# Will this change to a Trainium2 kernel pass its check?

The kernel runs 3 model parts in a row (eva02, sana, gemma270) on the 8 cores of one Trainium2 chip. It is written with Tile and Bass and kept as a source tree under src/, which a build step joins into one file. The check builds it, runs it in the instruction-level simulator with the race detector on, and compares the outputs with a reference. The source before the change passes.

## The change

~~~diff
--- a/src/eva02/attention.py
+++ b/src/eva02/attention.py
@@ -60,10 +60,10 @@
     s.pe.wait(*mix.s_read[0][0])
     warm(0, 2)
     rows = mx.rows(1, 6)
+    lanes = [(s.dve, s.dve.n)]
     mix.open(1, [])
     warm(7, 2)
     mix.divide(0, 2, end, on_act=False)
-    lanes = [(s.dve, s.dve.n)]
     end = mix.chunk(1, 3, rows, between=lambda r: warm(7, 3) if r == 1 else None)
     for i in range(2):
         s.hold(*mix.s_read[i][0], env.arena.pairs[i])
--- a/src/eva02/mlp_in.py
+++ b/src/eva02/mlp_in.py
@@ -9,12 +9,12 @@
     env.rows.wait(s)
     s.pe.wait_dma(env.sem("x_own"), 16)
     env.vec_a.transpose(s, c.ident, 0, 3)
-    env.vec_b.transpose(s, c.ident, 0, 4, lane=s.act)
+    env.vec_b.transpose(s, c.ident, 0, 2, lane=s.act)
     for ch in range(2):
         c5 = half(ch)
         env.rows.open(c.ones, ar.bank(ch), "e_b_o", c5)
         nc.tensor.matmul(ar.bank(ch), c.ident, t["x_own"][:, c5], start=False, stop=False)
-    spin(nc, s, ar, 2, c.ident, t["x_own"][:, 0:512], 12, [])
+    spin(nc, s, ar, 5, c.ident, t["x_own"][:, 0:512], 12, [])
 def out_projection(env, s, t):
     nc, ar = env.nc, env.arena
     norm = RowNorm(env, s, "e_m", EPS)
~~~

## Review

What does the code around the moved line in attention.py do with lanes, end and rows?

~~~text
$ cat -n src/eva02/attention.py | sed -n '1,80p'
1	from src.common.warm import spin
2	from src.eva02.mixing import Mixing
3	from src.eva02.project import K, Q, V, Projections
4	from src.eva02.scores import Maxima
5	from src.eva02.tables import table
6	from src.gemma270 import cache
7	def run(env, s, t):
8	    pr, mx, mix = Projections(env, s, t), Maxima(env, s, t), Mixing(env, s, t)
9	    warm = lambda bank, n: spin(env.nc, s, env.arena, bank, env.consts.ident, t["raw"][:, K, 0:512], n, [])
10	    pr.finish((K, 0))
11	    table(env, s, t, 0)
12	    trig = table(env, s, t, 1)
13	    s.dve.wait(s.dve, trig)
14	    s.pool.wait(s.dve, trig)
15	    pr.finish((Q, 0))
16	    pr.turn((K, 0))
17	    pr.finish((K, 1))
18	    pr.turn((Q, 0))
19	    env.stream.lift("start", s, s.pe, pr.last)
20	    pr.matmuls((V, 0), range(2))
21	    pr.turn((K, 1))
22	    pr.matmuls((V, 0), range(2, 5))
23	    for u in ((K, 0), (Q, 0)):
24	        s.pe.wait(*pr.turned[u])
25	    mx.unit(0, 0, 0, [pr.read[K, 1]])
26	    pr.finish((V, 0), range(5, 8))
27	    mx.unit(1, 0, 1, [pr.read[V, 0], pr.read[Q, 0]])
28	    s.pe.wait(s.dve, trig)
29	    pr.matmuls((Q, 1), range(4))
30	    mx.unit(2, 0, 0)
31	    pr.finish((Q, 1), range(4, 8))
32	    mx.unit(3, 0, 1)
33	    pr.matmuls((V, 1), range(3))
34	    pr.turn((Q, 1), on_pool=True)
35	    s.pe.wait(*pr.turned[K, 1])
36	    mx.unit(0, 1, 0)
37	    pr.finish((V, 1), range(3, 8))
38	    cache.load_values(env, s, t, s.pe, pr.last)
39	    mx.unit(1, 1, 1)
40	    pr.values(0, 6, pr.free[6])
41	    mx.unit(2, 1, 0)
42	    pr.values(1, 4, [pr.read[V, 1], pr.read[Q, 1]])
43	    s.pe.wait(*pr.free[7][0])
44	    warm(7, 3)
45	    mx.unit(3, 1, 1)
46	    warm(7, 8)
47	    mx.read[3] = [pr.read["val", 0]]
48	    s.pe.wait(*pr.turned[Q, 1])
49	    mx.prepare(0)
50	    rows = mx.rows(0, 6)
51	    mix.open(0, mx.read[0] + mx.read[1])
52	    warm(7, 2)
53	    s.pe.wait(*pr.read["val", 1])
54	    def between(r):
55	        if r == 1:
56	            warm(4, 4)
57	        mx.unit(4 + r // 2, r % 2, 3)
58	    end = mix.chunk(0, 2, rows, between)
59	    mx.prepare(1)
60	    s.pe.wait(*mix.s_read[0][0])
61	    warm(0, 2)
62	    rows = mx.rows(1, 6)
63	    mix.open(1, [])
64	    warm(7, 2)
65	    mix.divide(0, 2, end, on_act=False)
66	    lanes = [(s.dve, s.dve.n)]
67	    end = mix.chunk(1, 3, rows, between=lambda r: warm(7, 3) if r == 1 else None)
68	    for i in range(2):
69	        s.hold(*mix.s_read[i][0], env.arena.pairs[i])
70	    mix.divide(1, 3, end, on_act=True)
71	    s.hold(s.act, s.act.n, t["recip"])
72	    s.reads(env.consts.half, env.consts.first)
73	    lanes += [(s.pe, end), (s.act, s.act.n - 1), (s.pool, s.pool.n)]
74	    names = ("expand", "a0", "a1", "a2", "a3", "b0", "b1", "b2", "b3", "w_gain", "bias", "raw", "trig", "turn_a", "turn_b", "qk", "val", "probs", "m_row", "max_part", "max_neg", "max_t", "V")
75	    s.hold_all(lanes, *(t[n] for n in names))
~~~

The change also replaces the argument 4 with 2 in env.vec_b.transpose and 2 with 5 in spin. What stands in src/eva02/mlp_in.py around those lines, and which banks do the neighbouring lines use?

~~~text
$ cat -n src/eva02/mlp_in.py | sed -n '1,80p'
1	from src.common.linear import accumulate
2	from src.common.norm import RowNorm
3	from src.common.turn import Turner
4	from src.common.warm import spin
5	from src.eva02.config import EPS, half
6	from src.eva02.gate import products
7	def open_residual(env, s, t):
8	    nc, ar, c = env.nc, env.arena, env.consts
9	    env.rows.wait(s)
10	    s.pe.wait_dma(env.sem("x_own"), 16)
11	    env.vec_a.transpose(s, c.ident, 0, 3)
12	    env.vec_b.transpose(s, c.ident, 0, 4, lane=s.act)
13	    for ch in range(2):
14	        c5 = half(ch)
15	        env.rows.open(c.ones, ar.bank(ch), "e_b_o", c5)
16	        nc.tensor.matmul(ar.bank(ch), c.ident, t["x_own"][:, c5], start=False, stop=False)
17	    spin(nc, s, ar, 2, c.ident, t["x_own"][:, 0:512], 12, [])
18	def out_projection(env, s, t):
19	    nc, ar = env.nc, env.arena
20	    norm = RowNorm(env, s, "e_m", EPS)
21	    loads = [env.stream.take(s) for _ in range(3)]
22	    for ch in range(2):
23	        c5 = half(ch)
24	        p = s.pe.sig(accumulate(nc, s, ar.bank(ch), [(t["own"][:, k, :], loads[k // 3][1][:, k % 3, c5]) for k in range(8)], opened=True))
25	        norm.chunk(ar.bank(ch), (s.pe, p))
26	    for n, _ in loads:
27	        env.stream.give(s, n, p)
28	    norm.finish()
29	    spin(nc, s, ar, 2, env.consts.ident, t["own"][:].rearrange("p a b -> p (a b)")[:, 0:512], 8, [])
30	    return norm
31	def second_norm(env, s, t, norm):
32	    s.act.wait(s.dve, env.vec_a.ready)
33	    s.dve.wait(s.dve, env.vec_a.ready)
34	    nc, ar, xh, v, pair = env.nc, env.arena, t["xh_m"], env.vec_a, env.arena.pairs[0]
35	    q = [norm.apply(xh[:, i * 256:i * 256 + 256], pair[:, i * 256:i * 256 + 256]) for i in range(4)]
36	    tiles = [(xh[:, k * 128:k * 128 + 128], q[k // 2], v("e_g_m", k), v("e_b_m", k), t["h2T"][:, k, :]) for k in range(8)]
37	    turner = Turner(nc, s, ar, env.consts.ident, tiles, [2, 3, 6, 7], lanes=(s.act, s.dve))
38	    turner.pair(0)
39	    turner.pair(1)
40	    env.normed = q[3]
41	    return turner
42	def run(env, s, t):
43	    open_residual(env, s, t)
44	    turner = second_norm(env, s, t, out_projection(env, s, t))
45	    loads = {}
46	    products(env, s, t, loads, 0, 2, turner)
47	    s.uses(t["own"], t["x_own"], t["xh_m"])
48	    s.reads(env.consts.half, env.vec_a.cols, env.rows.tile)
49	    return loads
~~~

attention.py line 66 records s.dve.n after mix.divide(0) and lines 74-75 hold the listed tiles with it. The earlier capture may miss DVE work of mix.open and divide(0). What do open, chunk and divide do on DVE and with which tiles?

~~~text
$ cat -n src/eva02/mixing.py | sed -n '1,80p'
1	import concourse.bass as bass
2	from src.common.ops import FN, MULT
3	from src.eva02.config import SCALE, half
4	ROWS = [slice(0, 64), slice(64, 128)]
5	PROBS = 6
6	class Mixing:
7	    def __init__(self, env, s, t):
8	        self.s, self.t, self.nc, self.ar, self.c = s, t, env.nc, env.arena, env.consts
9	        self.odd = env.nc.vector.partition_id() % 2
10	        self.n, self.s_read, self.p_read, self.rec_read = 0, [[], []], [None] * PROBS, []
11	    def open(self, ch, waits):
12	        for w in waits:
13	            self.s.pe.wait(*w)
14	        self.ahead = [self._dots(ch, r) for r in range(2)]
15	    def chunk(self, ch, out_pair, waits, between=None):
16	        for w in waits:
17	            self.s.pe.wait(*w)
18	        exps = []
19	        for r in range(9):
20	            if r < 8:
21	                exps.append(self._scores(ch, r))
22	                if between:
23	                    between(r)
24	            if r > 0:
25	                self._products(r - 1, out_pair, exps[r - 1])
26	        return self.s.pe.n
27	    def _dots(self, ch, r):
28	        k, c5 = self.n % 2, half(ch)
29	        self.n += 1
30	        for w in self.s_read[k]:
31	            self.s.pe.wait(*w)
32	        for h in range(2):
33	            qk = self.t["qk"]
34	            self.nc.tensor.matmul(self.ar.pairs[k][:, half(h)], qk[ROWS[h], 1, r * 128:r * 128 + 128], qk[ROWS[h], 0, c5], start=True, stop=False)
35	        return k, (self.n - 1) % PROBS
36	    def _scores(self, ch, r):
37	        nc, s, t = self.nc, self.s, self.t
38	        k, slot = self.ahead[r] if r < 2 else self._dots(ch, r)
39	        c5 = half(ch)
40	        for h in range(2):
41	            v = nc.tensor.matmul(self.ar.pairs[k][:, half(h)], self.c.first[ROWS[h], :], t["m_row"][ROWS[h], c5], start=False, stop=True)
42	        p = s.pe.sig(v)
43	        if self.p_read[slot]:
44	            s.act.wait(*self.p_read[slot])
45	        s.act.wait(s.pe, p)
46	        a = s.act.sig(nc.scalar.activation(out=t["probs"][:, slot].rearrange("p h c -> p (h c)"), in_=self.ar.pairs[k][:, :], func=FN.Exp, scale=SCALE))
47	        self.s_read[k] = [(s.act, a)]
48	        return slot, a
49	    def _products(self, r, out_pair, exp):
50	        nc, s, t = self.nc, self.s, self.t
51	        slot, a = exp
52	        s.pe.wait(s.act, a)
53	        for b in range(2):
54	            for h in range(2):
55	                lhs = self.c.ones[:, 0:64] if b else t["val"][:, r, h * 64:h * 64 + 64]
56	                v = nc.tensor.matmul(self.ar.pairs[out_pair][ROWS[h], b * 512:b * 512 + 512], lhs, t["probs"][:, slot, h, :], start=r == 0, stop=r == 7)
57	        self.p_read[slot] = (s.pe, s.pe.sig(v))
58	    def divide(self, ch, out_pair, ready, on_act):
59	        nc, s, t, rec = self.nc, self.s, self.t, self.t["recip"]
60	        o = self.ar.pairs[out_pair]
61	        if on_act:
62	            for w in self.rec_read:
63	                s.act.wait(*w)
64	            s.act.wait(s.pe, ready)
65	            a = s.act.sig(nc.scalar.activation(out=rec[:], in_=o[:, 512:1024], func=FN.Ln))
66	            s.act.wait(s.act, a)
67	            a = s.act.sig(nc.scalar.activation(out=rec[:], in_=rec[:], func=FN.Exp, scale=-1.0))
68	            s.dve.wait(s.act, a)
69	        else:
70	            s.dve.wait(s.pe, ready)
71	            a = s.dve.sig(nc.vector.reciprocal(out=rec[:], in_=o[:, 512:1024]))
72	            s.dve.wait(s.dve, a)
73	        odd = self.odd if ch == 0 else 1 - self.odd
74	        out = t["mix"][:].rearrange("p (s two) c -> p two s c", two=2)[:, bass.ds(odd, 1)]
75	        n = s.dve.sig(nc.vector.tensor_tensor(out=out, in0=o[:, 0:512].rearrange("p (o s c) -> p o s c", o=1, s=4), in1=rec[:].rearrange("p (o s c) -> p o s c", o=1, s=4), op=MULT))
76	        self.rec_read = [(s.dve, n)]
77	        s.hold(s.dve, n, o, t["mix"], rec)
~~~

mlp_in.py line 12 now has PE transpose vec_b into bank 2, from where ACT copies it, and line 17 now spins on bank 5 instead of 2. Where are vec_a, vec_b, transpose, spin, hold_all and the arena's bank defined?

~~~text
$ grep -rnE 'def (transpose|spin|hold_all|hold|bank|uses|reads|wait|sig|rows|prepare|unit|free|note|take|give)\b|vec_a|vec_b|class ' src
src/sana/config.py:9:def rows(m):
src/sana/layer.py:21:    s.reads(env.consts.half, env.vec_b.cols, env.rows.tile)
src/sana/layer.py:33:class KeysBetween:
src/sana/layer.py:37:    def take(self, i, free):
src/sana/layer.py:65:        s.reads(env.vec_b.cols, env.consts.half)
src/sana/mlp.py:28:    nc, ar, xh, v = env.nc, env.arena, t["xh_s"], env.vec_b
src/sana/mlp.py:59:    nc, ar, v, got = env.nc, env.arena, env.vec_b, []
src/sana/enter.py:9:    nc, ar, x, xh, v = env.nc, env.arena, t["y"], t["xh_s"], env.vec_b
src/sana/enter.py:87:    s.reads(env.vec_b.cols, env.consts.half, env.rows.tile)
src/sana/attend.py:7:    nc, ar, v = env.nc, env.arena, env.vec_b
src/common/rowbias.py:2:class RowBias:
src/common/rowbias.py:12:    def wait(self, s):
src/common/turn.py:2:class Turner:
src/common/norm.py:5:class RowNorm:
src/common/warm.py:1:def spin(nc, s, arena, bank, lhsT, rhs, n, ready):
src/common/outputs.py:2:class Gathered:
src/common/arena.py:9:class Arena:
src/common/arena.py:23:    def bank(self, i):
src/common/stream.py:2:class Load:
src/common/stream.py:5:class Stream:
src/common/stream.py:54:    def take(self, s):
src/common/stream.py:60:    def give(self, s, n, count):
src/common/lanes.py:2:class Lane:
src/common/lanes.py:5:    def sig(self, inst):
src/common/lanes.py:9:    def wait(self, other, n):
src/common/lanes.py:15:class Section:
src/common/lanes.py:21:    def hold(self, lane, n, *tensors):
src/common/lanes.py:23:    def hold_all(self, waits, *tensors):
src/common/lanes.py:26:    def uses(self, *tensors):
src/common/lanes.py:28:    def reads(self, *tensors):
src/common/lanes.py:40:class Lanes:
src/common/consts.py:10:class Consts:
src/common/vectors.py:2:class Vectors:
src/common/vectors.py:27:    def transpose(self, s, ident, ready, bank, lane=None):
src/common/env.py:8:class Env:
src/common/env.py:14:        self.vec_a = Vectors(tc, arena, "vec_a", 1856, [("e_" + n, e(n)) for n in ("g_m", "b_m", "g_hid", "b_hid")]
src/common/env.py:16:        self.vec_b = Vectors(tc, arena, "vec_b", 2624, [("s_" + n, s(n)) for n in ("g_a", "b_a", "g_m", "b_m", "b_q", "b_mup")], overlap=True)
src/common/exchange.py:6:class Exchange:
src/gemma270/hand.py:12:def prepare(env, s, t):
src/gemma270/hand.py:13:    nc, v, c = env.nc, env.vec_a, env.consts
(66 lines in all)
~~~

mixing.py lines 11-77: divide(0) on DVE touches pair 2, recip and mix, and holds them itself at line 77; open issues PE work. Open hazards: the shortened DVE hold, and ACT reading bank 2 against the spin at mlp_in.py line 29. How do hold and lanes work?

~~~text
$ cat -n src/common/lanes.py | sed -n '1,60p'
1	from contextlib import contextmanager
2	class Lane:
3	    def __init__(self, eng, sem):
4	        self.eng, self.sem, self.n, self.seen = eng, sem, 0, {}
5	    def sig(self, inst):
6	        inst.then_inc(self.sem, 1)
7	        self.n += 1
8	        return self.n
9	    def wait(self, other, n):
10	        if n > self.seen.get(id(other), 0):
11	            self.seen[id(other)] = n
12	            self.eng.wait_ge(other.sem, n)
13	    def wait_dma(self, sem, n):
14	        self.eng.wait_ge(sem, n)
15	class Section:
16	    def __init__(self, nc, sems):
17	        self.pe, self.act, self.dve, self.pool = (
18	            Lane(e, s) for e, s in zip((nc.tensor, nc.scalar, nc.vector, nc.gpsimd), sems)
19	        )
20	        self.done, self.all, self.read, self.late, self.norm_read = {}, [], [], [], {}
21	    def hold(self, lane, n, *tensors):
22	        self.done.setdefault((lane.sem, n), []).extend(t[:] for t in tensors)
23	    def hold_all(self, waits, *tensors):
24	        for w in waits:
25	            self.hold(*w, *tensors)
26	    def uses(self, *tensors):
27	        self.all.extend(tensors)
28	    def reads(self, *tensors):
29	        self.read.extend(tensors)
30	    def close(self):
31	        first = max(self.pe.n - 1, 1)
32	        for tensor, given in self.late:
33	            if not given():
34	                self.hold(self.pe, first, tensor)
35	        self.hold(self.dve, 1, *self.read)
36	        lanes = [x for x in (self.pe, self.act, self.dve, self.pool) if x.n]
37	        for x in lanes:
38	            self.hold(x, x.n, *self.all)
39	        return self.done
40	class Lanes:
41	    def __init__(self, tc):
42	        self.tc = tc
43	        self.sets = [[tc.alloc_semaphore(f"{e}{i}") for e in ("pe", "act", "dve", "pool")] for i in range(2)]
44	        self.turn = 0
45	    @contextmanager
46	    def section(self, name):
47	        s = Section(self.tc.nc, self.sets[self.turn])
48	        self.turn ^= 1
49	        done = {}
50	        with self.tc.tile_critical(name=name, done=done):
51	            yield s
52	            done.update(s.close())
~~~

lanes.py lines 21-52: hold files tensors under (semaphore, count), and each section hands this mapping to tile_critical as done. How does arena.py map bank and pairs to memory, so that banks 2, 4 and 5 can be placed?

~~~text
$ cat -n src/common/arena.py | sed -n '1,50p'
1	from concourse import mybir
2	F32, BF16 = mybir.dt.float32, mybir.dt.bfloat16
3	SLOT, SLOTS = 7168, 14
4	SIZES = {"consts": 6656, "rows": 5120, "cache": 34816, "land": 19520, "work": 46272, "ring": SLOTS * SLOT}
5	REGIONS, TOTAL = {}, 0
6	for _name, _size in SIZES.items():
7	    REGIONS[_name] = (TOTAL, _size)
8	    TOTAL += _size
9	class Arena:
10	    def __init__(self, nc, ctx):
11	        self.nc, self.base = nc, -(-nc.sbuf_base // 64) * 64
12	        ctx.enter_context(nc.sbuf_tensor("arena", [128, TOTAL + 64], mybir.dt.uint8))
13	        self.pairs = [ctx.enter_context(nc.psum_tensor(f"pair{i}", [128, 1024], F32)) for i in range(4)]
14	    def place(self, name, shape, dtype, region, at):
15	        size = mybir.dt.size(dtype)
16	        for n in shape[1:]:
17	            size *= n
18	        start, length = REGIONS[region]
19	        assert at % 32 == 0 and at + size <= length, (name, region, at, size, length)
20	        return self.nc.alloc_sbuf_tensor_at(name, shape, dtype, offset=self.base + start + at)
21	    def place_all(self, plan):
22	        return {n: self.place(n, *p) for n, p in plan.items()}
23	    def bank(self, i):
24	        return self.pairs[i // 2][:, i % 2 * 512:i % 2 * 512 + 512]
25	    def bank16(self, i):
26	        return self.bank(i).bitcast(BF16)
~~~

arena.py lines 13 and 23-24: bank 2 is the first half of pair 1, bank 5 the second half of pair 2. Which waits guard the PE write and the ACT read of the bank that transpose takes as its argument, and what does it record in ready?

~~~text
$ cat -n src/common/vectors.py | sed -n '1,60p'
1	from src.common.ops import BF16, F32
2	class Vectors:
3	    def __init__(self, tc, arena, name, at, entries, overlap=False):
4	        self.nc, self.arena, self.entries, self.overlap, self.col, n = tc.nc, arena, entries, overlap, {}, 0
5	        for key, vec in entries:
6	            self.col[key] = n
7	            n += -(-vec.shape[0] // 128)
8	        self.n = n
9	        self.rows = arena.place(name + "_rows", [128, 128], BF16, "consts", at + 512)
10	        self.cols = arena.place(name + "_cols", [128, 128], F32, "consts", at)
11	        self.landed, self.total = tc.alloc_semaphore(name), 0
12	    def load(self, s, queue, clear):
13	        if clear:
14	            queue.wait_ge(s.dve.sem, s.dve.sig(self.nc.vector.memset(self.rows[:], 0.0)))
15	        s.uses(self.rows)
16	        for key, vec in self.entries:
17	            at, full = self.col[key], vec.shape[0] // 128
18	            if full:
19	                queue.dma_start(out=self.rows[at:at + full, :], in_=vec[0:full * 128].rearrange("(k p) -> k p", p=128)).then_inc(self.landed, 16)
20	                self.total += 16
21	            if vec.shape[0] % 128 and self.overlap:
22	                queue.dma_start(out=self.rows[at + full:at + full + 1, :], in_=vec[vec.shape[0] - 128:].unsqueeze(0)).then_inc(self.landed, 16)
23	                self.total += 16
24	            elif vec.shape[0] % 128:
25	                queue.dma_start(out=self.rows[at + full:at + full + 1, 0:vec.shape[0] % 128], in_=vec[full * 128:].unsqueeze(0)).then_inc(self.landed, 16)
26	                self.total += 16
27	    def transpose(self, s, ident, ready, bank, lane=None):
28	        lane = lane or s.dve
29	        s.pe.wait_dma(self.landed, self.total)
30	        s.pe.wait(s.dve, ready)
31	        ps = self.arena.bank16(bank)[:, 0:self.n]
32	        n = s.pe.sig(self.nc.tensor.transpose(ps, self.rows[0:self.n, :], ident[0:self.n, 0:self.n]))
33	        lane.wait(s.pe, n)
34	        s.uses(self.rows, self.cols)
35	        self.ready = lane.sig(self.nc.scalar.copy(self.cols[:, 0:self.n], ps) if lane is s.act else self.nc.vector.tensor_copy(self.cols[:, 0:self.n], ps))
36	        return self.ready
37	    def __call__(self, key, k=0):
38	        return self.cols[:, self.col[key] + k:self.col[key] + k + 1]
~~~

vectors.py lines 29-35: PE waits for the landed DMA, then writes the bank, and ACT copies it and signals. No wait there returns to PE. Does spin, which writes bank 2 at mlp_in.py line 29, add a wait of its own?

~~~text
$ cat -n src/common/warm.py | sed -n '1,30p'
1	def spin(nc, s, arena, bank, lhsT, rhs, n, ready):
2	    for w in ready:
3	        s.pe.wait(*w)
4	    width = rhs.shape[-1]
5	    for _ in range(n):
6	        v = nc.tensor.matmul(arena.bank(bank)[:, 0:width], lhsT, rhs, start=True, stop=True)
7	    return s.pe.sig(v)
~~~

spin gets an empty ready list, so warm.py shows no PE wait on ACT. Does RowNorm, whose chunk and finish stand before the spin at mlp_in.py line 29, make PE wait on ACT or DVE?

~~~text
$ cat -n src/common/norm.py | sed -n '1,80p'
1	from src.common.ops import F32, FN, MULT, SUB
2	def scratch(arena, name, at):
3	    p = lambda n, w, o: arena.place(f"{name}_{n}", [128, w], F32, "consts", at + o)
4	    return {"st": p("st", 36, 0), "mv": p("mv", 2, 160), "rs": p("rs", 1, 192)}
5	class RowNorm:
6	    def __init__(self, env, s, site, eps):
7	        self.site = site
8	        self.nc, self.s, self.m, self.eps, self.n = env.tc.nc, s, env.norms[site], env.consts.eps[eps], 0
9	        s.uses(*self.m.values())
10	        s.reads(env.consts.small)
11	    def chunk(self, src, *ready):
12	        i, self.n = self.n, self.n + 1
13	        for w in ready:
14	            self.s.dve.wait(*w)
15	        if i == 0 and self.s.norm_read.get(self.site):
16	            self.s.dve.wait(*self.s.norm_read[self.site])
17	        self.last = self.s.dve.sig(self.nc.vector.bn_stats(out=self.m["st"][:, 6 * i:6 * i + 6], in_=src))
18	        return self.last
19	    def finish(self):
20	        nc, s, m = self.nc, self.s, self.m
21	        s.dve.wait(s.dve, self.last)
22	        a = s.dve.sig(nc.vector.bn_aggr(out=m["mv"][:], in_=m["st"][:, 0:6 * self.n]))
23	        s.act.wait(s.dve, a)
24	        self.ready = s.act.sig(nc.scalar.activation(out=m["rs"][:], in_=m["mv"][:, 1:2], func=FN.Abs_reciprocal_sqrt, bias=self.eps, scale=1.0))
25	    def apply(self, out, src):
26	        s, m = self.s, self.m
27	        s.dve.wait(s.act, self.ready)
28	        s.norm_read[self.site] = (s.act, self.ready)
29	        return s.dve, s.dve.sig(self.nc.vector.tensor_scalar(out=out, in0=src, scalar1=m["mv"][:, 0:1], scalar2=m["rs"][:, 0:1], op0=SUB, op1=MULT))
~~~

RowNorm makes DVE and ACT wait, not PE. The out projection calls accumulate at mlp_in.py line 24 before the spin on bank 2. Does accumulate make PE wait on an engine that has passed the ACT copy?

~~~text
$ cat -n src/common/linear.py | sed -n '1,60p'
1	def accumulate(nc, s, out, pairs, opened=False, ready=(), before=None):
2	    pairs = list(pairs)
3	    for k, (lhsT, rhs) in enumerate(pairs):
4	        if before and k in before:
5	            before[k]()
6	        for w in ready[k:k + 1]:
7	            s.pe.wait(*w)
8	        v = nc.tensor.matmul(out, lhsT, rhs, start=not opened and k == 0, stop=k == len(pairs) - 1)
9	    return v
~~~

norm.py, linear.py and warm.py show no PE wait on ACT between mlp_in.py lines 12 and 29. For attention.py: does Maxima.rows sign its last DVE access to m_row and the max tiles before the new capture?

~~~text
$ cat -n src/eva02/scores.py | sed -n '1,75p'
1	from src.common.ops import MAX, MULT, X
2	from src.eva02.config import half as columns
3	ROWS = [slice(0, 64), slice(64, 128)]
4	class Maxima:
5	    def __init__(self, env, s, t):
6	        self.s, self.t, self.nc, self.ar, self.c = s, t, env.nc, env.arena, env.consts
7	        self.read = {}
8	    def unit(self, i, half, pair, free=()):
9	        nc, s, qk, banks = self.nc, self.s, self.t["qk"], self.ar.pairs[pair]
10	        for w in list(free) + self.read.get(pair, []):
11	            s.pe.wait(*w)
12	        for h in range(2):
13	            r = ROWS[h]
14	            v = nc.tensor.matmul(banks[:, columns(h)], qk[r, 0, i * 128:i * 128 + 128], qk[r, 1, columns(half)], start=True, stop=True)
15	        p = s.pe.sig(v)
16	        s.dve.wait(s.pe, p)
17	        n = s.dve.sig(nc.vector.tensor_reduce(out=self.t["max_part"][:, i, half], in_=banks[:].rearrange("p (h c) -> p h c", h=2), axis=X, op=MAX))
18	        self.read[pair] = [(s.dve, n)]
19	    def prepare(self, ch):
20	        nc, s, t = self.nc, self.s, self.t
21	        i4 = slice(ch * 4, ch * 4 + 4)
22	        s.dve.wait(s.dve, s.dve.n)
23	        n = s.dve.sig(nc.vector.tensor_tensor(out=t["max_t"][:], in0=t["max_part"][:, i4, 0], in1=t["max_part"][:, i4, 1], op=MAX))
24	        s.dve.wait(s.dve, n)
25	        self.ready = s.dve.sig(nc.vector.tensor_scalar(out=t["max_neg"][:, :, i4].rearrange("p h i -> p i h"), in0=t["max_t"][:], scalar1=-1.0, scalar2=None, op0=MULT))
26	    def rows(self, ch, bank):
27	        nc, s, t = self.nc, self.s, self.t
28	        for w in self.read[bank // 2]:
29	            s.pe.wait(*w)
30	        s.pe.wait(s.dve, self.ready)
31	        ps = self.ar.bank(bank)
32	        for h in range(2):
33	            for j in range(4):
34	                v = nc.tensor.matmul(ps[h * 64:h * 64 + 1, j * 128:j * 128 + 128], t["max_neg"][:, h, ch * 4 + j:ch * 4 + j + 1], self.c.ident, start=True, stop=True)
35	        p = s.pe.sig(v)
36	        c5 = columns(ch)
37	        s.dve.wait(s.pe, p)
38	        s.act.wait(s.pe, p)
39	        n = s.dve.sig(nc.vector.tensor_copy(t["m_row"][0:1, c5], ps[0:1, :]))
40	        a = s.act.sig(nc.scalar.copy(t["m_row"][64:65, c5], ps[64:65, :]))
41	        self.read[bank // 2] = [(s.dve, n), (s.act, a)]
42	        return self.read[bank // 2]
~~~

scores.py lines 39-42: rows signs its last DVE write, so the capture counts it. For bank 2, PE could also reach ACT through a wait hidden in another caller. Which lines of the whole of src make PE wait?

~~~text
$ grep -rnE 'pe\.wait|tensor\.wait_ge|wait_critical|all_engine_barrier' src
src/sana/mlp.py:16:        s.pe.wait(*turner.got[k])
src/sana/mlp.py:47:            s.pe.wait(*w)
src/sana/mlp.py:70:        s.pe.wait(*w)
src/sana/mlp.py:79:                s.pe.wait(*hid[k])
src/sana/enter.py:18:    s.pe.wait(s.dve, a)
src/sana/enter.py:36:            s.pe.wait(*h[8])
src/sana/enter.py:44:                s.pe.wait(*h[u * 3 + k])
src/sana/enter.py:65:    s.pe.wait(s.act, s.act.n)
src/sana/enter.py:66:    s.pe.wait(s.pool, s.pool.n)
src/sana/enter.py:69:        s.pe.wait(s.dve, v_ready[j // 3])
src/sana/attend.py:55:        s.pe.wait(*w)
src/sana/attend.py:60:            s.pe.wait(*w)
src/sana/attend.py:62:            s.pe.wait(*q[3 * b + j])
src/common/rowbias.py:13:        s.pe.wait_dma(self.landed, 16 * len(self.entries))
src/common/turn.py:9:            s.pe.wait(*w)
src/common/turn.py:12:            s.pe.wait(*ready)
src/common/warm.py:3:        s.pe.wait(*w)
src/common/stream.py:57:        s.pe.wait_dma(self.filled[n % SLOTS], self.target[n])
src/common/vectors.py:29:        s.pe.wait_dma(self.landed, self.total)
src/common/vectors.py:30:        s.pe.wait(s.dve, ready)
src/common/linear.py:7:            s.pe.wait(*w)
src/gemma270/hand.py:6:        s.pe.wait(*w)
src/gemma270/layer.py:5:        s.pe.wait_dma(env.sem("values"), 16 * cache.VALUE_PARTS)
src/gemma270/mlp.py:27:    s.pe.wait(s.dve, ready)
src/gemma270/mlp.py:44:    s.pe.wait(s.dve, ready)
src/gemma270/mlp.py:69:    s.pe.wait(s.dve, s.dve.sig(nc.vector.tensor_tensor(out=out, in0=y[:].rearrange("p k (r b) -> p k r b", b=2), in1=xs, op=ADD)))
src/gemma270/project.py:19:    s.pe.wait(s.dve, ready)
src/gemma270/project.py:49:    s.pe.wait(s.act, squares)
src/gemma270/rms.py:6:    s.pe.wait(*ready)
src/gemma270/leave.py:9:    s.pe.wait(s.dve, ready)
src/gemma270/cache.py:23:            s.pe.wait(*x)
src/gemma270/attend.py:7:    s.pe.wait(s.dve, ready[0])
src/gemma270/attend.py:12:    s.pe.wait(s.dve, ready[1])
src/gemma270/attend.py:23:    s.pe.wait(s.dve, n)
src/gemma270/attend.py:26:    s.pe.wait(s.dve, s.dve.sig(nc.vector.tensor_reduce(out=t["m_one"][0:8, :], in_=ar.bank16(5)[0:8, 0:128], axis=X, op=MAX, negate=True)))
src/gemma270/attend.py:40:    s.pe.wait(s.act, a)
src/eva02/mixing.py:13:            self.s.pe.wait(*w)
src/eva02/mixing.py:17:            self.s.pe.wait(*w)
src/eva02/mixing.py:31:            self.s.pe.wait(*w)
src/eva02/mixing.py:52:        s.pe.wait(s.act, a)
(61 lines in all)
~~~

The printed 40 of 61 lines name waits in the shared helpers, with none on ACT between the vec_b copy and mlp_in.py line 29; Turner's waits come later, at line 38.

## Verdict

1. The change captures lanes before mix.open and mix.divide in attention.py, moves the vec_b transpose from bank 4 to bank 2 and the first spin of mlp_in.py from bank 2 to bank 5.
2. Shortened DVE hold: scores.py line 39 signs the m_row copy before the capture. Mixing.open puts matmuls on PE; divide(0) uses pair 2, recip and mix, and holds these itself (mixing.py line 77). The listed tiles lose no DVE access. Closed.
3. Bank 5: it is the second half of pair 2, which is held at the DVE count of divide(0) (mixing.py line 77).
4. Bank 2, the weightiest risk: ACT copies vec_b from bank 2 (vectors.py lines 33-35). The second spin, mlp_in.py line 29, still writes all 512 columns of bank 2 with an empty ready list. Before the change ACT read bank 4, so that spin met no such reader.
5. PE waits: rowbias.py line 13, through env.rows.wait at mlp_in.py line 9, comes before the copy of line 12; between the copy and the spin, stream.py line 57 waits on DMA, accumulate gets no ready list, and RowNorm makes DVE and ACT wait, not PE. Turner's waits at line 38 come after line 29.
6. Nothing orders the ACT read before the PE write, so it is a data race even if ACT likely finishes first. PSUM coverage of the detector was not shown and is weighed as likely.

Forecast: data race.

## The check

~~~text
tile_stack_eva02_sana_gemma270.py: 47 modules, 1946 lines
E   concourse.bass_interp.WorkerRaceCondition: Worker process crashed during simulation: 1 (exit code 1), 2 (exit code 1), 3 (exit code 1), 4 (exit code 1), 5 (exit code 1), 6 (exit code 1), 7 (exit code 1), 8 (exit code 1)
E   Worker 1 raised bass_rust.PsumBankConflict: PSUM bank conflict (core 0): PE WRITE(pair1) and the earlier Activation READ(pair1) both use PSUM bank 2, partitions 0-31, and nothing orders them: the earlier instruction is Activation instruction #45 and engine PE is only synchronized with Activation instructions through #44. Two engines may not access one 2048-byte PSUM bank within the same 32-partition quadrant at the same time, reads included and whether or not their bytes overlap (here partitions 0-127 on Activation and 0-127 on PE): the bank is one single-ported RAM per partition and the hardware does not arbitrate. On trn2 the NEFF runs to completion and NRT reports TRAINIUM_NC_ERROR_TYPE_PSUM_COLLISION (NRT_EXEC_COMPLETED_WITH_ERR, code 1004), a colliding read can return corrupted data and a colliding Activation or DVE write is mostly dropped; measured for every pairing of a PE write, an Activation read or write and a DVE read or write in one block, clean across quadrants and across banks. Order the two with a semaphore wait, or put them on different banks. (neuron-cc's schedul
E   Prior Instruction I-5260 : ACT TensorCopy wait:S[act1]>=26 out=[dt.float32@timed_kernel/vec_b_cols_117_set:[[128, 128], [1, 57]]] in=[dt.bfloat16@pair1_set:[[2048, 128], [1, 57]]]  update:S[act0]++1 layer=timed_kernel
E   Current Instruction I-5304 :  PE Matmult out=[dt.float32@pair1_set:[[1024, 128], [1, 512]]] in=[dt.bfloat16@timed_kernel/own_164_set:[[1024, 128], [1, 512]], dt.bfloat16@timed_kernel/tables_b_109_set:[[384, 128], [1, 128]]] start_tensor_calc=True stop_tensor_calc=True tile_size=(128, 128) tile_position=(0, 0)  layer=timed_kernel
E   Prior READ AP: PhysicalAccessPattern(ap=[[2048, 128], [1, 57]], offset=0, dtype=dt.bfloat16, dynamic_ap_info=None, memref='pair1', memsetref='pair1_set', shape_register=None, bass_ap=None)
E   Current WRITE AP: PhysicalAccessPattern(ap=[[1024, 128], [1, 512]], offset=0, dtype=dt.float32, dynamic_ap_info=None, memref='pair1', memsetref='pair1_set', shape_register=None, bass_ap=None)
E   Prior Instruction Traceback:
E     File "test_sim_stack_eva02_sana_gemma270.py", line 1161, in test_tile_stack_eva02_sana_gemma270
E       _rtest()
E     File "test_sim_stack_eva02_sana_gemma270.py", line 867, in test_tile_stack_eva02_sana_gemma270
E       _ret = tile_stack_eva02_sana_gemma270_kernel(tc, ins, outs)
E     File "src/main.py:17, in tile_stack_eva02_sana_gemma270_kernel
E       schedule__run(common_env__Env(tc, common_arena__Arena(tc.nc, ctx), ins), outs)
E     File "src/schedule.py:42, in schedule__run
E       sana_layer__enter_section(env, t, ex, eva02_layer__run(env, t, ex))
E     File "src/eva02/layer.py:13, in eva02_layer__run
E       loads = eva02_mlp_in__run(env, s, t)
E     File "src/eva02/mlp_in.py:43, in eva02_mlp_in__run
E       eva02_mlp_in__open_residual(env, s, t)
E     File "src/eva02/mlp_in.py:12, in eva02_mlp_in__open_residual
E       env.vec_b.transpose(s, c.ident, 0, 2, lane=s.act)
E     File "src/common/vectors.py:35, in transpose
E       self.ready = lane.sig(self.nc.scalar.copy(self.cols[:, 0:self.n], ps) if lane is s.act else self.nc.vector.tensor_copy(self.cols[:, 0:self.n], ps))
E   Current Instruction Traceback:
E     File "test_sim_stack_eva02_sana_gemma270.py", line 1161, in test_tile_stack_eva02_sana_gemma270
E       _rtest()
E     File "test_sim_stack_eva02_sana_gemma270.py", line 867, in test_tile_stack_eva02_sana_gemma270
E       _ret = tile_stack_eva02_sana_gemma270_kernel(tc, ins, outs)
E     File "src/main.py:17, in tile_stack_eva02_sana_gemma270_kernel
E       schedule__run(common_env__Env(tc, common_arena__Arena(tc.nc, ctx), ins), outs)
E     File "src/schedule.py:42, in schedule__run
E       sana_layer__enter_section(env, t, ex, eva02_layer__run(env, t, ex))
E     File "src/eva02/layer.py:13, in eva02_layer__run
E       loads = eva02_mlp_in__run(env, s, t)
E     File "src/eva02/mlp_in.py:44, in eva02_mlp_in__run
E       turner = eva02_mlp_in__second_norm(env, s, t, eva02_mlp_in__out_projection(env, s, t))
E     File "src/eva02/mlp_in.py:29, in eva02_mlp_in__out_projection
E       common_warm__spin(nc, s, ar, 2, env.consts.ident, t["own"][:].rearrange("p a b -> p (a b)")[:, 0:512], 8, [])
E     File "src/common/warm.py:6, in common_warm__spin
E       v = nc.tensor.matmul(arena.bank(bank)[:, 0:width], lhsT, rhs, start=True, stop=True)
E   (The other workers' errors are in this exception's `raised`, and on stderr.)
1 failed
~~~

## Finding the cause

The check reports a PSUM bank conflict on bank 2, ACT at vectors.py line 35 against PE at warm.py line 6 from mlp_in.py line 29. Which banks does gate.py's products use next, and how are pairs 1 and 2 held, so that the spin could move to bank 5?

~~~text
$ cat -n src/eva02/gate.py | sed -n '1,80p'
1	from src.common.linear import accumulate
2	from src.common.ops import FN, MULT
3	from src.eva02.config import CHUNK, chunk
4	ORDER = (((0, 0), 2), ((0, 1), 3), ((1, 0), 0), ((1, 1), 1), ((0, 2), 2), ((1, 2), 3))
5	def keep_residual(env, s, t, turner):
6	    nc, ar = env.nc, env.arena
7	    for i, x in enumerate(turner.got[1::2]):
8	        s.hold(*x, t["h2T"], ar.pairs[(1, 1, 3, 3)[i]])
9	    nc.scalar.preload_act_table_set("silu_and_others")
10	    s.act.wait(*env.normed)
11	    a = s.act.sig(nc.scalar.copy(t["x2"][:], ar.pairs[0][:, :]))
12	    s.hold(s.act, a, t["x2"], ar.pairs[0])
13	def products(env, s, t, loads, first, last, turner=None):
14	    nc, ar, c = env.nc, env.arena, env.consts
15	    silu, hid, read = {}, {}, {}
16	    turns = {1: lambda: turner.pair(2), 2: lambda: turner.pair(3)}
17	    for n in range(first, last):
18	        (tile, j), pair = ORDER[n]
19	        src, banks, done = t[("h2T", "h2T_par")[tile]], (2 * pair, 2 * pair + 1), []
20	        if j not in loads:
21	            loads[j] = [env.stream.take(s) for _ in range(2)]
22	        for w in read.get(pair, []):
23	            s.pe.wait(*w)
24	        for i in range(2):
25	            env.rows.open(c.ones, ar.bank(banks[i])[:, 0:CHUNK], ("e_b_gate", "e_b_up")[i], chunk(j))
26	        for i in range(2):
27	            pairs = [(src[:, k, :], loads[j][i][1][:, k, :]) for k in range(8)]
28	            ready, before = (turner.got, turns if n == i == 0 else None) if turner else ((), None)
29	            done.append(s.pe.sig(accumulate(nc, s, ar.bank(banks[i])[:, 0:CHUNK], pairs, True, ready, before)))
30	            if n == i == 0:
31	                keep_residual(env, s, t, turner)
32	            if tile:
33	                env.stream.give(s, loads[j][i][0], done[i])
34	        if n == 0:
35	            env.stream.lift("h_mlp", s, s.pe, done[1])
36	        out = t["hid"][:, tile, chunk(j)]
37	        s.act.wait(s.pe, done[0])
38	        if n - 3 in hid:
39	            s.act.wait(s.dve, hid[n - 3])
40	        silu[n] = s.act.sig(nc.scalar.activation(out=t["silu"][:, n % 3], in_=ar.bank(banks[0])[:, 0:CHUNK], func=FN.Silu))
41	        s.dve.wait(s.pe, done[1])
42	        s.dve.wait(s.act, silu[n])
43	        hid[n] = s.dve.sig(nc.vector.tensor_tensor(out=out, in0=ar.bank(banks[1])[:, 0:CHUNK], in1=t["silu"][:, n % 3], op=MULT))
44	        s.dve.wait(s.dve, hid[n])
45	        stat = s.dve.sig(nc.vector.bn_stats(out=t["stat"][:, tile, 6 * j:6 * j + 6], in_=out))
46	        read[pair] = [(s.dve, hid[n])]
47	    for pair, readers in read.items():
48	        s.hold_all(readers, ar.pairs[pair])
49	    s.hold(s.dve, stat, t["stat"], t["hid"], t["silu"])
50	def rest(env, s, t, loads):
51	    products(env, s, t, loads, 2, 6)
52	    env.nc.scalar.preload_act_table_set("abs_reciprocal_sqrt_and_small")
53	    s.uses(t["h2T"], t["h2T_par"])
54	    s.reads(env.consts.half, env.rows.tile)
~~~

gate.py lines 4 and 19-25 answer that products starts on pair 2, banks 4 and 5, with PE writes, and line 48 holds that pair; keep_residual holds pair 1 at counts from turner.got. Does the check pass when the second spin of mlp_in.py also goes to bank 5?

The message names a PsumBankConflict in bank 2 of pair1: the PE matmul of spin (mlp_in.py line 29, warm.py line 6) against the ACT copy of vec_b (mlp_in.py line 12, vectors.py line 35). PE transposes into bank 2 and signals, ACT waits for it and copies, Activation instruction #45, but PE is synchronized with Activation instructions through #44. Between the two, PE waits for the loads and own, and the spin has an empty ready list. The changed line 12 moved the copy from bank 4 to bank 2; the change moved the spin of line 17 to bank 5 but left that of line 29 on bank 2. Bank 5 has no ACT or DVE reader in mlp_in.py before products, whose first write there is on PE too.

~~~diff
--- a/src/eva02/mlp_in.py
+++ b/src/eva02/mlp_in.py
@@ -26,7 +26,7 @@
     for n, _ in loads:
         env.stream.give(s, n, p)
     norm.finish()
-    spin(nc, s, ar, 2, env.consts.ident, t["own"][:].rearrange("p a b -> p (a b)")[:, 0:512], 8, [])
+    spin(nc, s, ar, 5, env.consts.ident, t["own"][:].rearrange("p a b -> p (a b)")[:, 0:512], 8, [])
     return norm
 def second_norm(env, s, t, norm):
     s.act.wait(s.dve, env.vec_a.ready)
~~~

The check likely passes. The next PE write to bank 2 is that of Turner.pair(0), which waits for a DVE count that follows RowNorm's ACT signal, and that signal comes after the vec_b copy on ACT.

~~~text
tile_stack_eva02_sana_gemma270.py: 47 modules, 1946 lines
Relative error of output 0 in the simulator: 4.780e-03
Relative error of output 1 in the simulator: 4.270e-03
Relative error of output 2 in the simulator: 5.745e-03
1 passed
~~~

## Why

The changed line 12 of src/eva02/mlp_in.py makes PE transpose vec_b into bank 2 of pair1, from where ACT copies it (src/common/vectors.py line 35). The change moved the spin of line 17 to bank 5 but left the spin of line 29 on bank 2, with an empty ready list. The check reported PsumBankConflict: PE was synchronized with Activation instructions through #44, while the copy was #45. Moving just the line 29 spin to bank 5 made the check pass, with the earlier capture of lanes in src/eva02/attention.py still in place. In these runs, the ACT copy of vec_b and the line 29 spin, with no wait ordering them, failed when both used bank 2 and held on separate banks: 4 and 2 before the change, 2 and 5 in the version that passed.

Read before the verdict: src/eva02/attention.py:1-80, src/eva02/mlp_in.py:1-80, src/eva02/mixing.py:1-80, src/common/lanes.py:1-60, src/common/arena.py:1-50, src/common/vectors.py:1-60, src/common/warm.py:1-30, src/common/norm.py:1-80, src/common/linear.py:1-60, src/eva02/scores.py:1-75.
